# Will this change to a Trainium2 kernel pass its check?

The kernel runs 3 model parts in a row (wan, longf, mobilellm) on the 8 cores of one Trainium2 chip. It is written with Tile and Bass and kept as a source tree under src/, which a build step joins into one file. The check builds it, runs it in the instruction-level simulator with the race detector on, and compares the outputs with a reference. The source before the change passes.

## The change

~~~diff
--- a/src/common/consts.py
+++ b/src/common/consts.py
@@ -9,6 +9,7 @@
         Buf("ident", (128, 128), BF16, stages[0], last),
         Buf("turn", (128, 128), BF16, stages[0], last),
         Buf("ones", (128, 128), BF16, stages[0], last),
+        Buf("exact_ones", (8, 128), F32, stages[0], last),
         Buf("values", (128, 16), F32, stages[0], last),
     ]
 class Consts:
@@ -22,7 +23,9 @@
         self.stage = arena["tables"]
         fetch(ctx, nc.sync, "tables", [(self.stage[:], nc.inline_tensor(table, name="pair_tables")[:, :, :])], [self.stage])
         self.ident, self.turn, self.ones = arena["ident"], arena["turn"], arena["ones"]
+        self.exact_ones = arena["exact_ones"]
         nc.gpsimd.memset(self.ones[:], 1.0)
+        nc.gpsimd.memset(self.exact_ones[:], 1.0)
         self.nc, self.values, self.known = nc, arena["values"], {}
         self.exact = self.stage[:, 0, :]
     def cast(self):
--- a/src/wan/cross.py
+++ b/src/wan/cross.py
@@ -4,11 +4,9 @@
 from src.common.tables import LN_EXP
 from src.common.types import ACT, ALU, AXIS, F32
 from src.common.vectors import wide
-from src.wan.config import HEADS, KT, T
+from src.wan.config import KT
 from src.wan.proj import query_scale, row_sums
 S, TR, AV, ACC = (4, 5, 6, 7), (3,), (2,), (0, 1)
-def source_keys(ctx, xg, rk, j):
-    ctx.nc.vector.tensor_mul(ctx.arena["ck"][:, 2 * j:2 * j + 2, :], xg[:], rk[:].unsqueeze(1).broadcast_to([128, 2, T]))
 def queries(ctx, t, xb, cq, stat, stat_in):
     nc, a, vec = ctx.nc, ctx.arena, ctx.vecs["wan"]
     sq = a.next("csq")
--- a/src/wan/layer.py
+++ b/src/wan/layer.py
@@ -1,14 +1,15 @@
-from src.common.order import along, chain, drain, first
-from src.wan import attention, cross, ffn, ln1, mod, output, proj, reduce, start
+from src.common.order import along, chain, drain
+from src.wan import attention, cross, ffn, ln1, mod, proj, reduce, source, start
 from src.wan.config import HEADS, T
 from src.wan.proj import TURN
 def begin(ctx, fetch_more):
     a = ctx.arena
     start.inputs(ctx)
     ctx.stream.ahead(3)
+    start.source_vectors(ctx)
     start.vectors(ctx)
+    start.memory_rows(ctx)
     ctx.stream.ahead(6)
-    start.memory_rows(ctx)
     start.more_vectors(ctx)
     fetch_more()
     ctx.consts.cast()
@@ -25,6 +26,9 @@
     drain(part)
     sent = mod.post(ctx)
     start.products(ctx)
+    start.source_products(ctx)
+    drain(start.memory(ctx), source.project(ctx))
+    ctx.source_sent = source.send(ctx)
     start.rotary(ctx)
     ln1.residual(ctx, 1, res[1])
     mod.land(ctx, sent)
@@ -63,26 +67,12 @@
     ctx.q_sums = proj.row_sums(ctx, TURN, "q", sq, a["qstat"], a["qstat_in"], [slice(0, 128), slice(128, 256)])
     ctx.arrivals = [*ctx.net.forward(ctx.k_sent), *ctx.net.forward(ctx.v_sent)]
     yield
-def source_keys(ctx):
-    a, vec = ctx.arena, ctx.vecs["wan"]
-    start.more_products(ctx)
-    yield from start.memory(ctx)
-    sq, pairs = a.next("sq"), []
-    yield from proj.heads(ctx, "w_ck", lambda k: a["memT"][:, k, :], lambda i: a["gg"][:, i:i + 1], lambda i: a["bg"][:, 12 + i:13 + i],
-                          lambda i: vec.col("b_ck", i), sq, lambda j, xg: pairs.append(xg))
-    t = proj.post_key_sums(ctx, "mstat", sq, "mstat", "mstat_in")
-    yield
-    rk = a.next("rk")
-    proj.key_scale(ctx, "mstat", t, "mstat", "mstat_in", rk)
-    for j in range(3):
-        cross.source_keys(ctx, pairs[j], rk, j)
-    yield
-def source_values(ctx):
-    a = ctx.arena
-    yield from proj.values(ctx, "w_cv", lambda t, k: a["memT"][:, k, 128 * t:128 * t + 128], a["cv"])
 def before_attention(ctx, res):
     proj.query_scale(ctx, "q", ctx.q_sums, ctx.arena["qstat"], ctx.arena["qstat_in"], ctx.arena["rq"])
+    ctx.vecs["wan"].turn(TURN)
     yield
+    yield from source.finish(ctx, ctx.source_sent)
+    ctx.net.retire("source", ctx.nc.vector)
     mod.biases(ctx)
     for r in res:
         yield from reduce.add_bias(ctx, r, 0)
@@ -94,8 +84,7 @@
     for _ in range(HEADS + 2):
         next(k)
     drain(along(values(ctx), (k, 0, 1)), queries(ctx))
-    ck, cv = source_keys(ctx), source_values(ctx)
-    drain(along(ck, (before_attention(ctx, res), 2, 1), (prepare, 3, 1)))
+    drain(before_attention(ctx, res), prepare)
     ctx.stream.hold(net, ctx.arrivals[-1])
     for t in ctx.arrivals:
         net.land(t, nc.tensor)
@@ -104,7 +93,7 @@
     mix, xb, cq, stat, stat_in, rc = ([a.next(n) for _ in range(2)] for n in ("mixT", "xb", "cqT", "cstat", "cstat_in", "rc"))
     out = [reduce.attention_out(ctx, t, "w_o", mix[t], res[t], xb[t], 2, "in_o") for t in range(2)]
     query = [cross.queries(ctx, t, xb[t], cq[t], stat[t], stat_in[t]) for t in range(2)]
-    drain(along(attention.attend(ctx, k_tiles, v_rows, mix), (first(2, cv), 2, 0.5), (out[0], 9, 1), (cv, 12, 1)))
+    drain(along(attention.attend(ctx, k_tiles, v_rows, mix), (out[0], 9, 1)))
     for name in ("k_near", "k_far", "k_hop", "v_near", "v_far", "v_hop"):
         net.retire(name, nc.tensor)
     mix2, xb2 = [a.next("mixT") for _ in range(2)], [a.next("xb") for _ in range(2)]
--- a/src/wan/plan.py
+++ b/src/wan/plan.py
@@ -10,14 +10,17 @@
         Buf("b_vrows", (16, 128), BF16, s, s), Buf("b_vcols", (128, 16), F32, s, s),
         Buf("e_vrows", (24, 128), BF16, s, "w_mod"), Buf("e_vcols", (128, 24), F32, s, "w_q"),
         Buf("w_vrows", (96, 128), BF16, s, "w_mem"), Buf("w_vcols", (128, 96), F32, s, "w_down"),
-        Buf("bg", (128, 18), F32, s, "w_mem"), Buf("gg", (128, 6), F32, s, "w_mem"),
+        Buf("s_vrows", (8, 128), BF16, s, "w_mod"), Buf("s_vcols", (128, 8), F32, s, "w_mod"),
+        Buf("bg", (128, 12), F32, s, "w_q"), Buf("gg", (128, 2), F32, s, "w_mod"), Buf("bg_source", (128, 2), F32, s, "w_mod"),
         Buf("mod_own", (128, 9), F32, s, "w_mod"), Buf("mod_rows", (9, 128), F32, s, "w_mod"),
         Buf("mods_rows", (72, 128), F32, s, "w_mod"), Buf("mods", (128, 72), F32, s, "w_down"),
         Buf("mod_plus", (128, 2, KT), F32, s, "w_up"), Buf("mod_bias", (128, 3, KT), F32, s, "w_down"),
         Buf("x_rows", (128, 2, 1536), BF16, s, "w_mod"), Buf("n_rows", (128, 2, 1536), BF16, s, "w_mod"),
         Buf("bn", (128, 2, 3, 6), F32, s, s), Buf("mv", (128, 2, 2), F32, s, s),
         Buf("nT", (128, 2, KT, 128), BF16, s, "w_mod"),
-        Buf("mem_rows", (128, 2, 1536), BF16, s, "w_mem"), Buf("memT", (128, KT, MEM), BF16, "w_mem", "w_att"),
+        Buf("mem_rows", (128, 2, 1536), BF16, s, "w_mod"), Buf("memT", (128, KT, MEM), BF16, s, "w_mod"),
+        Buf("ck_part", (128, 2, MEM), BF16, s, "w_q"), Buf("cv_part", (128, 2, 192), BF16, s, "w_q"),
+        Buf("ck_sq", (128, 2, MEM), BF16, s, "w_mod"), Buf("ck_sum", (1, MEM), F32, s, "w_q"), Buf("ck_sums", (8, MEM), F32, s, "w_mem"),
         Buf("xres", (128, KT, 128), F32, s, "w_down", copies=2),
         Buf("hT", (128, 2, KT, 128), BF16, "w_mod", "w_q"),
         Buf("cs_rows", (128, 2, 2, 64), BF16, s, "w_mod"), Buf("cs_twice", (128, 2, 2, 128), BF16, s, "w_mod"),
@@ -25,10 +28,9 @@
         Buf("xg", (128, 2, T), BF16, "w_kv", "w_mem", copies=3), Buf("sq", (128, 6, T), BF16, "w_kv", "w_mem", copies=2),
         Buf("t1", (128, 2, T), F32, "w_kv", "w_mem", copies=2), Buf("t3", (128, 2, T), F32, "w_kv", "w_mem", copies=3),
         Buf("kstat", (128, T), F32, "w_kv", "w_q"), Buf("kstat_in", (128, T), F32, s, "w_kv"),
-        Buf("mstat", (128, T), F32, "w_mem", "w_mem"), Buf("mstat_in", (128, T), F32, s, "w_mem"),
         Buf("rk", (128, T), F32, "w_kv", "w_mem", copies=2),
         Buf("qstat", (128, 2), F32, s, "w_down"), Buf("qstat_in", (128, 2), F32, s, "w_down"), Buf("rq", (128, 2), F32, s, "w_down"),
-        Buf("ck", (128, 6, MEM), BF16, "w_mem", "w_ln2"), Buf("cv", (128, 2, 768), BF16, "w_mem", "w_ln2"),
+        Buf("ck", (128, 6, MEM), BF16, s, "w_ln2"), Buf("cv", (128, 2, 768), BF16, s, "w_ln2"),
         Buf("k_own", (128, 6, T), BF16, "w_kv", "w_att"), Buf("k_in", (128, 6, T), BF16, s, "w_att", copies=3),
         Buf("v_own", (128, 2, 768), BF16, "w_kv", "w_att"), Buf("v_in", (128, 2, 768), BF16, s, "w_att", copies=3),
         Buf("qT", (128, 6, T), BF16, "w_q", "w_att"),
@@ -58,7 +60,9 @@
         out.append(Load(f"{w}.{c}", ((0, 128, (12, n)), None, tall(ins["wan_" + w], slice(384 * c, 384 * c + n)))))
     for c in range(3):
         tall12("w_mod", c)
-    for w in ("w_k", "w_v", "w_q", "w_ck", "w_cv"):
+    out.append(Load("w_ckv", ((0, 128, (12, 192)), None, tall(ins["wan_w_ck"], slice(0, 192))),
+                    ((12 * 192, 128, (12, 192)), None, tall(ins["wan_w_cv"], slice(0, 192)))))
+    for w in ("w_k", "w_v", "w_q"):
         for c in range(2):
             tall12(w, c)
     for w in ("w_o", "w_cq", "w_co"):
--- /dev/null
+++ b/src/wan/source.py
@@ -0,0 +1,53 @@
+from src.common.exchange import RANKS, Send
+from src.common.matmul import accumulate
+from src.common.norms import rsqrt
+from src.common.types import ACT, F32
+from src.wan.config import D, EPS, KT, MEM
+ACC = (0, 1, 2, 3)
+COLS = 192
+def project(ctx):
+    nc, a, vec = ctx.nc, ctx.arena, ctx.vecs["source"]
+    mem, ck, cv, sq = a["memT"], a["ck_part"], a["cv_part"], a["ck_sq"]
+    wk, wv = ctx.stream.get("w_ckv", shape=(12, COLS)), ctx.stream.get("w_ckv", 12 * COLS, shape=(12, COLS))
+    for j, n in enumerate((128, 64)):
+        ps = ctx.banks.take(ACC, (128, MEM), F32)
+        accumulate(nc, ps[:n], [(wk[:, k, 128 * j:128 * j + n], mem[:, k, :]) for k in range(KT)])
+        nc.scalar.activation(ck[:n, j, :], ps[:n], ACT.Identity, bias=a["bg_source"][:n, j:j + 1], scale=a["gg"][:n, j:j + 1])
+        nc.scalar.activation(sq[:n, j, :], ps[:n], ACT.Square, bias=vec.col("b_ck", j)[:n])
+        yield
+    ps = ctx.banks.take(ACC, (1, MEM), F32)
+    accumulate(nc, ps[:], [(ctx.consts.ones[:n, 0:1], sq[:n, j, :]) for j, n in enumerate((128, 64))])
+    nc.vector.tensor_copy(a["ck_sum"][:], ps[:])
+    for t in range(2):
+        ps = ctx.banks.take(ACC, (128, COLS), F32)
+        accumulate(nc, ps[:], [(mem[:, k, 128 * t:128 * t + 128], wv[:, k, :]) for k in range(KT)])
+        nc.scalar.copy(cv[:, t, :], ps[:])
+        yield
+def send(ctx):
+    a = ctx.arena
+    ck, cv, sums = a["ck"], a["cv"], a["ck_sums"]
+    def table(r):
+        side, block = divmod(r, 4)
+        out = [Send(q, sums[r:r + 1, :], a["ck_sum"][:], 1) for q in range(RANKS)]
+        for g in range(4):
+            to = 2 * g + side
+            for j in range(3):
+                head, half = divmod(3 * block + j, 2)
+                rows = slice(64 * (j % 2), 64 * (j % 2) + 64)
+                out.append(Send(to, ck[64 * half:64 * half + 64, head, :], a["ck_part"][rows, j // 2, :], 4))
+            out += [Send(to, cv[:, t, COLS * block:COLS * block + COLS], a["cv_part"][:, t, :], 8) for t in range(2)]
+        return out
+    return ctx.net.post("source", table, [ck, cv, sums], [a["ck_part"], a["cv_part"], a["ck_sum"]])
+def finish(ctx, sent):
+    nc, a = ctx.nc, ctx.arena
+    ctx.net.land(sent, nc.vector)
+    ps = ctx.banks.take((3,), (128, MEM), F32)
+    nc.tensor.matmul(ps[:], ctx.consts.exact_ones[:RANKS, :], a["ck_sums"][:], start=True, stop=True)
+    rk = a.next("rk")
+    rsqrt(ctx, rk[:], ps[:], D, EPS)
+    yield
+    for j in range(3):
+        rows = a["ck"][:, 2 * j:2 * j + 2, :]
+        nc.vector.tensor_mul(rows, rows, rk[:].unsqueeze(1).broadcast_to([128, 2, MEM]))
+        yield
+
--- a/src/wan/specs.py
+++ b/src/wan/specs.py
@@ -2,10 +2,11 @@
 def specs():
     out = {"wan_x": (GROUP, None), "wan_cos": (GROUP, None), "wan_sin": (GROUP, None),
            "wan_w_mod": (None, ALL), "wan_b_mod": (ALL,)}
-    for n in ("q", "k", "v", "cq", "ck", "cv"):
+    for n in ("q", "k", "v", "cq"):
         out[f"wan_w_{n}"], out[f"wan_b_{n}"] = (None, SIDE), (SIDE,)
-    for n in ("qn", "kn", "cqn", "ckn"):
-        out[f"wan_g_{n}"] = (SIDE,)
+    out["wan_w_ck"] = out["wan_w_cv"] = (None, ALL)
+    out["wan_b_ck"] = out["wan_g_ckn"] = out["wan_g_cqn"] = (ALL,)
+    out["wan_b_cv"] = out["wan_g_qn"] = out["wan_g_kn"] = (SIDE,)
     out["wan_w_o"] = out["wan_w_co"] = out["wan_w_down"] = (SIDE, None)
     out["wan_w_up"], out["wan_b_up"] = (None, SIDE), (SIDE,)
     return out
--- a/src/wan/start.py
+++ b/src/wan/start.py
@@ -13,18 +13,20 @@
     ctx.vecs["early"] = Vectors(ctx, "e_", [(n, ctx.ins["wan_" + n]) for n in ("b_q", "b_k", "g_qn", "g_kn")], ctx.nc.scalar)
     a = ctx.arena
     fetch(ctx, ctx.nc.scalar, "cs", [(a["cs_rows"][:, i], ctx.ins[n].rearrange("(t p) e -> p t e", p=128)) for i, n in enumerate(("wan_cos", "wan_sin"))], [a["cs_rows"]])
+def source_vectors(ctx):
+    ctx.vecs["source"] = Vectors(ctx, "s_", [(n, ctx.ins["wan_" + n]) for n in ("b_ck", "g_ckn", "g_cqn")], ctx.nc.scalar)
 def more_vectors(ctx):
-    names = ["b_ck", "g_ckn", "g_cqn", "b_cq", "b_v", "b_cv", "b_o", "b_co", "b_down", "b_up"]
+    names = ["b_cq", "b_v", "b_cv", "b_o", "b_co", "b_down", "b_up"]
     ctx.vecs["wan"] = Vectors(ctx, "w_", [(n, ctx.ins["wan_" + n]) for n in names], ctx.nc.sync)
 def products(ctx):
     v = ctx.vecs["early"]
     v.turn(RING)
     ctx.nc.vector.tensor_mul(ctx.arena["bg"][:, 0:12], v.col("b_q", 0, 12), v.col("g_qn", 0, 12))
-def more_products(ctx):
-    nc, a, v = ctx.nc, ctx.arena, ctx.vecs["wan"]
+def source_products(ctx):
+    nc, a, v = ctx.nc, ctx.arena, ctx.vecs["source"]
     v.turn(RING)
-    nc.vector.tensor_mul(a["gg"][:], v.col("g_ckn", 0, 6), v.col("g_cqn", 0, 6))
-    nc.vector.tensor_mul(a["bg"][:, 12:18], v.col("b_ck", 0, 6), a["gg"][:])
+    nc.vector.tensor_mul(a["gg"][:], v.col("g_ckn", 0, 2), v.col("g_cqn", 0, 2))
+    nc.vector.tensor_mul(a["bg_source"][:], v.col("b_ck", 0, 2), a["gg"][:])
 def rotary(ctx):
     nc, a = ctx.nc, ctx.arena
     rows, twice = a["cs_rows"], a["cs_twice"]
~~~

## Review

The diff's new src/wan/source.py imports RANKS and Send from src/common/exchange.py and hands net.post a table with eight sum sends plus twenty tile sends, with fourth arguments 1, 4 and 8. What do post, land and retire do with semaphores, counts and readiness of the remote tiles?

~~~text
$ cat -n src/common/exchange.py | sed -n '1,80p'
1	from dataclasses import dataclass, field
2	from concourse.replica_groups import get_cc_xor_peer_info
3	N_ARMS = 128
4	RANKS = 8
5	GROUPS = (2, 4, 6)
6	@dataclass
7	class Send:
8	    to: int
9	    out: object
10	    src: object
11	    engines: int = 16
12	    def count(self, rank):
13	        return min(self.engines, 16 if (self.to ^ rank) < 4 else 8)
14	@dataclass
15	class Line:
16	    recv: object
17	    sent: object
18	    arrived: int = 0
19	    left: int = 0
20	@dataclass
21	class Transfer:
22	    line: Line
23	    arrive: int
24	    leave: int
25	    dsts: list
26	    srcs: list
27	def _mask(full, n):
28	    bits = [b for b in range(16) if full >> b & 1][:n]
29	    return sum(1 << b for b in bits)
30	class Net:
31	    def __init__(self, tc):
32	        self.tc, self.nc, self.open, self.shared = tc, tc.nc, {}, {}
33	        self.lines, self.turn, self.pairs = 0, 0, [[], []]
34	    def _peer(self, arm, rank, to, n):
35	        p = get_cc_xor_peer_info(arm.logical, rank ^ to, node_id_4=arm.node_id_4)
36	        return dict(pid=p.peer_pid, routing_id=p.peer_routing_id, dma_engine_mask=_mask(p.peer_dma_mask, n))
37	    def local(self, name):
38	        if name not in self.shared:
39	            self.shared[name] = self.tc.alloc_semaphore("net_" + name)
40	        return self.shared[name]
41	    def line(self, name):
42	        self.lines += 1
43	        return Line(*(self.tc.alloc_semaphore(f"{name}{self.lines}_{end}", fresh=True) for end in ("recv", "sent")))
44	    def post(self, name, table, dsts, srcs, after=None, line=None):
45	        nc = self.nc
46	        sends = {r: table(r) for r in range(RANKS)}
47	        arrive = {r: sum(s.count(q) for q in sends for s in sends[q] if s.to == r) for r in range(RANKS)}
48	        leave = {r: sum(s.count(r) for s in sends[r]) for r in range(RANKS)}
49	        line = line or self.line(name)
50	        all_in, all_out = max(arrive.values()), max(leave.values())
51	        line.arrived, line.left = line.arrived + all_in, line.left + all_out
52	        t = Transfer(line, line.arrived, line.left, dsts, srcs)
53	        posted = self.local("posted")
54	        with self.tc.tile_critical(done={(posted, 1): srcs + dsts}):
55	            if after is not None:
56	                nc.gpsimd.wait_ge(after.line.recv, after.arrive)
57	            for arm in nc.gpsimd.switch_core_id(n=N_ARMS):
58	                r = arm.logical % RANKS
59	                for s in sends[r]:
60	                    nc.gpsimd.remote_dma(s.out, s.src, remote_sem=line.recv, local_sem=line.sent, **self._peer(arm, r, s.to, s.count(r)))
61	                for sem, short in ((line.recv, all_in - arrive[r]), (line.sent, all_out - leave[r])):
62	                    if short:
63	                        nc.gpsimd.sem_inc(sem, short)
64	            nc.gpsimd.nop().then_inc(posted, 1)
65	        self.open[name] = t
66	        return t
67	    def land(self, t, engine):
68	        here = self.local(f"here_{engine.engine.name}")
69	        with self.tc.tile_critical(done={(here, 1): t.dsts}):
70	            engine.wait_ge(t.line.recv, t.arrive)
71	            engine.clobber_nop([engine.lower_ap(d if _is_ap(d) else d[:]) for d in t.dsts])
72	            engine.nop().then_inc(here, 1)
73	        t.dsts = []
74	    def retire(self, name, engine):
75	        t = self.open.pop(name)
76	        gone = self.local(f"gone_{engine.engine.name}")
77	        with self.tc.tile_critical(done={(gone, 1): t.srcs}):
78	            engine.wait_ge(t.line.sent, t.leave)
79	            engine.clobber_nop([engine.lower_ap(s if _is_ap(s) else s[:]) for s in t.srcs])
80	            engine.nop().then_inc(gone, 1)
~~~

Net.post (lines 44-66) sums the engine counts per rank and pads the shortfall, and makes srcs and dsts done only on posted; it has no wait for the receiver's memory, and after adds a wait on the poster's own recv semaphore for an earlier transfer. The diff moves ck to start at s through Buf and arena; how does src/common/arena.py place buffers, and when do two tiles share bytes?

~~~text
$ cat -n src/common/arena.py | sed -n '1,75p'
1	from dataclasses import dataclass
2	from concourse import bass, mybir
3	BANK = 2048
4	LIMIT = 212_800
5	@dataclass(frozen=True)
6	class Buf:
7	    name: str
8	    shape: tuple
9	    dtype: object
10	    first: str
11	    last: str
12	    copies: int = 1
13	    @property
14	    def slot_bytes(self):
15	        n = 1
16	        for d in self.shape[1:]:
17	            n *= d
18	        return -(-n * mybir.dt.size(self.dtype) // 32) * 32
19	    @property
20	    def bytes(self):
21	        return self.slot_bytes * self.copies
22	def place(bufs, stages):
23	    at = {s: i for i, s in enumerate(stages)}
24	    span = {b.name: (at[b.first], at[b.last]) for b in bufs}
25	    placed = {}
26	    for b in sorted(bufs, key=lambda b: -b.bytes * (1 + span[b.name][1] - span[b.name][0])):
27	        lo, hi = span[b.name]
28	        assert lo <= hi, b.name
29	        taken = sorted((placed[o.name], placed[o.name] + o.bytes) for o in bufs
30	                       if o.name in placed and span[o.name][0] <= hi and lo <= span[o.name][1])
31	        off = 0
32	        for a, z in taken:
33	            if off + b.bytes <= a:
34	                break
35	            off = max(off, z)
36	        assert off + b.bytes <= LIMIT, f"SBUF plan: no room for {b.name}"
37	        placed[b.name] = off
38	    return placed
39	class Arena:
40	    def __init__(self, pool, bufs, stages):
41	        self.pool, self.bufs = pool, {b.name: b for b in bufs}
42	        assert len(self.bufs) == len(bufs), "two buffers of one name"
43	        self.offsets, self.made, self.turn = place(bufs, stages), {}, {}
44	    def __getitem__(self, name):
45	        if name not in self.made:
46	            self.made[name] = self.next(name)
47	        return self.made[name]
48	    def next(self, name):
49	        b = self.bufs[name]
50	        turn = self.turn[name] = self.turn.get(name, -1) + 1
51	        off = self.offsets[name] + b.slot_bytes * (turn % b.copies)
52	        return self.pool.tile(list(b.shape), b.dtype, name=f"{name}_{turn}", offset=off)
53	class Banks:
54	    def __init__(self, pool):
55	        self.pool, self.turn, self.count = pool, {}, 0
56	    def take(self, ring, shape, dtype):
57	        turn = self.turn[ring] = self.turn.get(ring, -1) + 1
58	        self.count += 1
59	        bank = ring[turn % len(ring)]
60	        return self.pool.tile(list(shape), dtype, name=f"ps{self.count}", offset=bank * BANK)
~~~

The function place in src/common/arena.py packs by size times span and lets two Bufs share bytes only where their stage spans are disjoint, up to LIMIT 212_800; tiles of one Buf reuse its slots by turn % copies. So a new Buf's first and last decide which other Bufs may share its bytes. The consts.py hunk spans stages[0] to last. How does src/schedule.py order the stages, and what else precedes wan's first stage s?

~~~text
$ cat -n src/schedule.py | sed -n '1,60p'
1	from src.common import consts
2	from src.common.arena import Arena, Banks
3	from src.common.context import Ctx
4	from src.common.exchange import Net
5	from src.common.order import chain, drain
6	from src.common.rank0 import store
7	from src.common.stream import Stream, ring_buf
8	from src.common.tables import Tables
9	from src.common.types import BF16
10	from src.longf import handover as longf_handover
11	from src.longf import layer as longf
12	from src.longf import output as longf_output
13	from src.longf import plan as longf_plan
14	from src.longf import start as longf_start
15	from src.mobilellm import handover as mobilellm_handover
16	from src.mobilellm import layer as mobilellm
17	from src.mobilellm import plan as mobilellm_plan
18	from src.mobilellm import start as mobilellm_start
19	from src.wan import layer as wan
20	from src.wan import output as wan_output
21	from src.wan import plan as wan_plan
22	def run(tc, ins, outs, sbuf, psum):
23	    nc = tc.nc
24	    stages = wan_plan.STAGES + longf_plan.STAGES + mobilellm_plan.STAGES
25	    arena = Arena(sbuf, [ring_buf(stages), *consts.bufs(stages), *wan_plan.bufs(), *longf_plan.bufs(stages[0]), *mobilellm_plan.bufs(stages[0])], stages)
26	    ctx = Ctx(nc, tc, ins, outs, arena, Banks(psum))
27	    ctx.net, ctx.rank, ctx.tables = Net(tc), nc.partition_id(), Tables(nc)
28	    ctx.stream = Stream(tc, arena, wan_plan.loads(ins) + longf_plan.loads(ins) + mobilellm_plan.loads(ins))
29	    holds = [nc.dram_tensor(f"y{i}_hold", shape, BF16) for i, shape in enumerate(([1024, 1536], [640, 768]))]
30	    with tc.manual_schedule():
31	        ctx.consts = consts.Consts(ctx)
32	        handed = []
33	        wan.run(ctx, lambda: (longf_start.fetches(ctx), mobilellm_start.fetches(ctx)),
34	                chain(longf.prepare(ctx), mobilellm.prepare(ctx)), lambda: handed.append(longf_handover.send(ctx)))
35	        drain(wan_output.rows(ctx))
36	        y0 = wan_output.send(ctx, holds[0])
37	        longf.run(ctx, handed[0])
38	        longf_output.rows(ctx)
39	        h = mobilellm_handover.columns(ctx)
40	        mobilellm_handover.rows(ctx)
41	        y1 = longf_output.send(ctx, holds[1])
42	        def stores():
43	            ctx.stream.ahead(99)
44	            for i, t in enumerate((y0, y1)):
45	                ctx.net.land(t, nc.sync)
46	                store(ctx, outs[i][:, :], holds[i][:, :])
47	        mobilellm.run(ctx, h, stores)
48	        mobilellm.store_rows(ctx)
49	    for name in list(ctx.net.open):
50	        ctx.net.retire(name, nc.sync)
~~~

The plan.py hunks change Buf spans and the Load list around w_ckv. What are the whole set of wan Bufs, their stages and the order of Loads in src/wan/plan.py?

~~~text
$ cat -n src/wan/plan.py | sed -n '1,80p'
1	from src.common.arena import Buf
2	from src.common.stream import Load, tall
3	from src.common.types import BF16, F32
4	from src.wan.config import FF_OWN, KT, MEM, T, UP_TILES
5	STAGES = ["w_start", "w_mod", "w_kv", "w_q", "w_mem", "w_att", "w_cross", "w_ln2", "w_up", "w_down", "w_out"]
6	def bufs():
7	    s = "w_start"
8	    return [
9	        Buf("cond_rows", (12, 128), BF16, s, s), Buf("condT", (128, 12), BF16, s, s),
10	        Buf("b_vrows", (16, 128), BF16, s, s), Buf("b_vcols", (128, 16), F32, s, s),
11	        Buf("e_vrows", (24, 128), BF16, s, "w_mod"), Buf("e_vcols", (128, 24), F32, s, "w_q"),
12	        Buf("w_vrows", (96, 128), BF16, s, "w_mem"), Buf("w_vcols", (128, 96), F32, s, "w_down"),
13	        Buf("bg", (128, 18), F32, s, "w_mem"), Buf("gg", (128, 6), F32, s, "w_mem"),
14	        Buf("mod_own", (128, 9), F32, s, "w_mod"), Buf("mod_rows", (9, 128), F32, s, "w_mod"),
15	        Buf("mods_rows", (72, 128), F32, s, "w_mod"), Buf("mods", (128, 72), F32, s, "w_down"),
16	        Buf("mod_plus", (128, 2, KT), F32, s, "w_up"), Buf("mod_bias", (128, 3, KT), F32, s, "w_down"),
17	        Buf("x_rows", (128, 2, 1536), BF16, s, "w_mod"), Buf("n_rows", (128, 2, 1536), BF16, s, "w_mod"),
18	        Buf("bn", (128, 2, 3, 6), F32, s, s), Buf("mv", (128, 2, 2), F32, s, s),
19	        Buf("nT", (128, 2, KT, 128), BF16, s, "w_mod"),
20	        Buf("mem_rows", (128, 2, 1536), BF16, s, "w_mem"), Buf("memT", (128, KT, MEM), BF16, "w_mem", "w_att"),
21	        Buf("xres", (128, KT, 128), F32, s, "w_down", copies=2),
22	        Buf("hT", (128, 2, KT, 128), BF16, "w_mod", "w_q"),
23	        Buf("cs_rows", (128, 2, 2, 64), BF16, s, "w_mod"), Buf("cs_twice", (128, 2, 2, 128), BF16, s, "w_mod"),
24	        Buf("cosT", (128, T), F32, s, "w_q"), Buf("sinT", (128, T), F32, s, "w_q"),
25	        Buf("xg", (128, 2, T), BF16, "w_kv", "w_mem", copies=3), Buf("sq", (128, 6, T), BF16, "w_kv", "w_mem", copies=2),
26	        Buf("t1", (128, 2, T), F32, "w_kv", "w_mem", copies=2), Buf("t3", (128, 2, T), F32, "w_kv", "w_mem", copies=3),
27	        Buf("kstat", (128, T), F32, "w_kv", "w_q"), Buf("kstat_in", (128, T), F32, s, "w_kv"),
28	        Buf("mstat", (128, T), F32, "w_mem", "w_mem"), Buf("mstat_in", (128, T), F32, s, "w_mem"),
29	        Buf("rk", (128, T), F32, "w_kv", "w_mem", copies=2),
30	        Buf("qstat", (128, 2), F32, s, "w_down"), Buf("qstat_in", (128, 2), F32, s, "w_down"), Buf("rq", (128, 2), F32, s, "w_down"),
31	        Buf("ck", (128, 6, MEM), BF16, "w_mem", "w_ln2"), Buf("cv", (128, 2, 768), BF16, "w_mem", "w_ln2"),
32	        Buf("k_own", (128, 6, T), BF16, "w_kv", "w_att"), Buf("k_in", (128, 6, T), BF16, s, "w_att", copies=3),
33	        Buf("v_own", (128, 2, 768), BF16, "w_kv", "w_att"), Buf("v_in", (128, 2, 768), BF16, s, "w_att", copies=3),
34	        Buf("qT", (128, 6, T), BF16, "w_q", "w_att"),
35	        Buf("p", (128, 1024), BF16, "w_att", "w_ln2", copies=3),
36	        Buf("pT", (128, 8, 128), BF16, "w_att", "w_ln2", copies=2),
37	        Buf("st", (128, 8), F32, s, "w_down", copies=6),
38	        Buf("mixT", (128, 6, 128), BF16, "w_att", "w_up", copies=2),
39	        Buf("xa", (128, 4, 128), F32, "w_att", "w_up", copies=3),
40	        Buf("xb", (128, KT, 128), BF16, "w_att", "w_up", copies=2),
41	        Buf("part", (128, 4, 128), BF16, "w_att", "w_down", copies=6),
42	        Buf("in_o", (128, 4, 128), BF16, "w_q", "w_cross", copies=6),
43	        Buf("in_co", (128, 4, 128), BF16, "w_att", "w_up", copies=6),
44	        Buf("in_down", (128, 4, 128), BF16, "w_ln2", "w_down", copies=6),
45	        Buf("cqT", (128, 6, 128), BF16, "w_att", "w_ln2", copies=2), Buf("csq", (128, 6, 128), BF16, "w_att", "w_cross", copies=1),
46	        Buf("cstat", (128, 1), F32, s, "w_down", copies=2), Buf("cstat_in", (128, 1), F32, s, "w_down", copies=2),
47	        Buf("rc", (128, 1), F32, s, "w_down", copies=2),
48	        Buf("mean", (128, 128), F32, "w_ln2", "w_up", copies=2), Buf("rstd", (128, 128), F32, "w_ln2", "w_up", copies=2),
49	        Buf("cen", (128, KT, 128), BF16, "w_ln2", "w_up", copies=2), Buf("sq2", (128, KT, 128), BF16, "w_ln2", "w_up", copies=2),
50	        Buf("h2T", (128, 2, KT, 128), BF16, "w_ln2", "w_up"),
51	        Buf("hid", (128, UP_TILES, T), BF16, "w_up", "w_down"),
52	        Buf("x3T", (128, KT, T), BF16, "w_down", "w_out"), Buf("x3b", (128, 8, 6, 32), BF16, "w_down", "l_qkv"),
53	        Buf("y_rows", (128, 2, 1536), BF16, "w_out", "m_out"),
54	    ]
55	def loads(ins):
56	    out = []
57	    def tall12(w, c, n=384):
58	        out.append(Load(f"{w}.{c}", ((0, 128, (12, n)), None, tall(ins["wan_" + w], slice(384 * c, 384 * c + n)))))
59	    for c in range(3):
60	        tall12("w_mod", c)
61	    for w in ("w_k", "w_v", "w_q", "w_ck", "w_cv"):
62	        for c in range(2):
63	            tall12(w, c)
64	    for w in ("w_o", "w_cq", "w_co"):
65	        for c in range(2):
66	            if w == "w_cq":
67	                tall12(w, c)
68	            else:
69	                out.append(Load(f"{w}.{c}", ((0, 128, (6, 768)), None, tall(ins["wan_" + w], slice(768 * c, 768 * c + 768)))))
70	    for c in range(6):
71	        tall12("w_up", c, min(384, FF_OWN - 384 * c))
72	    down = ins["wan_w_down"]
73	    for c in range(6):
74	        cols = slice(256 * c, 256 * c + 256)
75	        out.append(Load(f"w_down.{c}", ((0, 128, (17, 256)), None, tall(down[0:17 * 128, :], cols)),
76	                        ((17 * 256, 64, (256,)), None, down[17 * 128:FF_OWN, cols])))
77	    return out
~~~

schedule.py shows wan's stages first, nothing before w_start; plan.py places ck, cv and ck_sums from w_start in the changed lists, and three Bufs end at w_q although their send retires in before_attention. What is the program order around begin, keys, queries and before_attention in src/wan/layer.py, which the diff edits?

~~~text
$ cat -n src/wan/layer.py | sed -n '1,80p'
1	from src.common.order import along, chain, drain, first
2	from src.wan import attention, cross, ffn, ln1, mod, output, proj, reduce, start
3	from src.wan.config import HEADS, T
4	from src.wan.proj import TURN
5	def begin(ctx, fetch_more):
6	    a = ctx.arena
7	    start.inputs(ctx)
8	    ctx.stream.ahead(3)
9	    start.vectors(ctx)
10	    ctx.stream.ahead(6)
11	    start.memory_rows(ctx)
12	    start.more_vectors(ctx)
13	    fetch_more()
14	    ctx.consts.cast()
15	    mod.activate(ctx)
16	    for t in range(2):
17	        ln1.stats(ctx, t)
18	    mod.condition(ctx)
19	    part = mod.own_part(ctx)
20	    for t in range(2):
21	        ln1.normalize(ctx, t)
22	        next(part)
23	    res = [a.next("xres") for _ in range(2)]
24	    ln1.residual(ctx, 0, res[0])
25	    drain(part)
26	    sent = mod.post(ctx)
27	    start.products(ctx)
28	    start.rotary(ctx)
29	    ln1.residual(ctx, 1, res[1])
30	    mod.land(ctx, sent)
31	    ln1.modulate(ctx)
32	    return res
33	def keys(ctx):
34	    a, nc, vec = ctx.arena, ctx.nc, ctx.vecs["early"]
35	    sq, sums = a.next("sq"), []
36	    def done(j, xg):
37	        t3 = a.next("t3")
38	        proj.rope(ctx, xg, lambda t1, t2: nc.vector.tensor_add(t3[:], t1[:], t2[:]))
39	        sums.append(t3)
40	    yield from proj.heads(ctx, "w_k", lambda k: a["hT"][:, :, k, :], lambda i: vec.col("g_kn", i), lambda i: a["bg"][:, 6 + i:7 + i],
41	                          lambda i: vec.col("b_k", i), sq, done)
42	    t = proj.post_key_sums(ctx, "kstat", sq, "kstat", "kstat_in")
43	    yield
44	    rk = a.next("rk")
45	    proj.key_scale(ctx, "kstat", t, "kstat", "kstat_in", rk)
46	    wide = rk[:].unsqueeze(1).broadcast_to([128, 2, T])
47	    for j in range(3):
48	        nc.vector.tensor_mul(a["k_own"][:, 2 * j:2 * j + 2, :], sums[j][:], wide)
49	    ctx.k_sent = ctx.net.gather("k", *ctx.k_in, a["k_own"])
50	    yield
51	def values(ctx):
52	    a = ctx.arena
53	    yield from proj.values(ctx, "w_v", lambda t, k: a["hT"][:, t, k, :], a["v_own"])
54	    ctx.v_sent = ctx.net.gather("v", *ctx.v_in, a["v_own"])
55	    yield
56	def queries(ctx):
57	    a, nc, vec = ctx.arena, ctx.nc, ctx.vecs["early"]
58	    sq = a.next("sq")
59	    def done(j, xg):
60	        proj.rope(ctx, xg, lambda t1, t2: nc.vector.tensor_add(a["qT"][:, 2 * j:2 * j + 2, :], t1[:], t2[:]))
61	    yield from proj.heads(ctx, "w_q", lambda k: a["hT"][:, :, k, :], lambda i: vec.col("g_qn", i), lambda i: a["bg"][:, i:i + 1],
62	                          lambda i: vec.col("b_q", i), sq, done)
63	    ctx.q_sums = proj.row_sums(ctx, TURN, "q", sq, a["qstat"], a["qstat_in"], [slice(0, 128), slice(128, 256)])
64	    ctx.arrivals = [*ctx.net.forward(ctx.k_sent), *ctx.net.forward(ctx.v_sent)]
65	    yield
66	def source_keys(ctx):
67	    a, vec = ctx.arena, ctx.vecs["wan"]
68	    start.more_products(ctx)
69	    yield from start.memory(ctx)
70	    sq, pairs = a.next("sq"), []
71	    yield from proj.heads(ctx, "w_ck", lambda k: a["memT"][:, k, :], lambda i: a["gg"][:, i:i + 1], lambda i: a["bg"][:, 12 + i:13 + i],
72	                          lambda i: vec.col("b_ck", i), sq, lambda j, xg: pairs.append(xg))
73	    t = proj.post_key_sums(ctx, "mstat", sq, "mstat", "mstat_in")
74	    yield
75	    rk = a.next("rk")
76	    proj.key_scale(ctx, "mstat", t, "mstat", "mstat_in", rk)
77	    for j in range(3):
78	        cross.source_keys(ctx, pairs[j], rk, j)
79	    yield
80	def source_values(ctx):
~~~

The plan.py hunk inserts Load w_ckv with two parts, and source.py calls stream.get twice on it. How does src/common/stream.py slot, order and release the ring of weights?

~~~text
$ cat -n src/common/stream.py | sed -n '1,75p'
1	from src.common.arena import Buf
2	from src.common.types import BF16
3	SLOT = 4608
4	SLOTS = 9
5	def ring_buf(stages):
6	    return Buf("ring", (128, SLOT), BF16, stages[0], stages[-1], copies=SLOTS)
7	class Load:
8	    def __init__(self, name, *parts):
9	        self.name, self.parts = name, parts
10	    def issue(self, tc, slot, sem):
11	        with tc.tile_critical(done={(sem, 16 * len(self.parts)): [slot]}):
12	            for where, cols, src in self.parts:
13	                dst = view(slot, *where)
14	                tc.nc.sync.dma_start(out=dst if cols is None else dst[:, :, cols], in_=src).then_inc(sem, 16)
15	class Stream:
16	    def __init__(self, tc, arena, loads):
17	        self.tc, self.arena, self.loads = tc, arena, list(loads)
18	        self.issued, self.slots = 0, {}
19	        self.sems = [tc.alloc_semaphore(f"ring{i}") for i in range(SLOTS)]
20	    def ahead(self, n=1):
21	        for _ in range(min(n, len(self.loads) - self.issued)):
22	            load, slot = self.loads[self.issued], self.arena.next("ring")
23	            load.issue(self.tc, slot, self.sems[self.issued % SLOTS])
24	            self.issued += 1
25	            self.slots[load.name] = slot
26	    def hold(self, net, t):
27	        here = net.local("held")
28	        with self.tc.tile_critical(done={(here, 1): []}):
29	            self.tc.nc.sync.wait_ge(t.line.recv, t.arrive)
30	            self.tc.nc.sync.nop().then_inc(here, 1)
31	    def get(self, name, off=0, parts=128, shape=None):
32	        while name not in self.slots:
33	            self.ahead()
34	        return view(self.slots[name], off, parts, shape)
35	def view(slot, off, parts, shape):
36	    n = 1
37	    for d in shape:
38	        n *= d
39	    assert off + n <= SLOT, (off, shape)
40	    flat = slot[0:parts, off:off + n]
41	    return flat if len(shape) == 1 else flat.rearrange("p (a b) -> p a b", a=shape[0])
42	def tall(src, cols):
43	    return src.rearrange("(k p) n -> p k n", p=128)[:, :, cols]
~~~

The start.py hunk makes Vectors with prefix s_ from b_ck, g_ckn and g_cqn, each an eighth under ALL. How are rows fetched, memory_rows and memory issued, and on which queues and banks, in src/wan/start.py?

~~~text
$ cat -n src/wan/start.py | sed -n '1,75p'
1	from src.common.fetch import fetch
2	from src.common.transpose import rows_to_cols
3	from src.common.vectors import Vectors
4	from src.wan.config import KT
5	RING = (4, 5, 6, 7)
6	def inputs(ctx):
7	    nc, a, ins = ctx.nc, ctx.arena, ctx.ins
8	    fetch(ctx, nc.sync, "cond", [(a["cond_rows"][:], ins["wan_cond"].rearrange("o (t p) -> (o t) p", p=128))], [a["cond_rows"]])
9	    x = a["x_rows"]
10	    fetch(ctx, nc.scalar, "x", [(x[:, t, :], ins["wan_x"][128 * t:128 * t + 128, :]) for t in range(2)], [x])
11	    ctx.vecs["b_mod"] = Vectors(ctx, "b_", [("b_mod", ins["wan_b_mod"])], nc.scalar)
12	def vectors(ctx):
13	    ctx.vecs["early"] = Vectors(ctx, "e_", [(n, ctx.ins["wan_" + n]) for n in ("b_q", "b_k", "g_qn", "g_kn")], ctx.nc.scalar)
14	    a = ctx.arena
15	    fetch(ctx, ctx.nc.scalar, "cs", [(a["cs_rows"][:, i], ctx.ins[n].rearrange("(t p) e -> p t e", p=128)) for i, n in enumerate(("wan_cos", "wan_sin"))], [a["cs_rows"]])
16	def more_vectors(ctx):
17	    names = ["b_ck", "g_ckn", "g_cqn", "b_cq", "b_v", "b_cv", "b_o", "b_co", "b_down", "b_up"]
18	    ctx.vecs["wan"] = Vectors(ctx, "w_", [(n, ctx.ins["wan_" + n]) for n in names], ctx.nc.sync)
19	def products(ctx):
20	    v = ctx.vecs["early"]
21	    v.turn(RING)
22	    ctx.nc.vector.tensor_mul(ctx.arena["bg"][:, 0:12], v.col("b_q", 0, 12), v.col("g_qn", 0, 12))
23	def more_products(ctx):
24	    nc, a, v = ctx.nc, ctx.arena, ctx.vecs["wan"]
25	    v.turn(RING)
26	    nc.vector.tensor_mul(a["gg"][:], v.col("g_ckn", 0, 6), v.col("g_cqn", 0, 6))
27	    nc.vector.tensor_mul(a["bg"][:, 12:18], v.col("b_ck", 0, 6), a["gg"][:])
28	def rotary(ctx):
29	    nc, a = ctx.nc, ctx.arena
30	    rows, twice = a["cs_rows"], a["cs_twice"]
31	    for i in range(2):
32	        dup = twice[:, i].rearrange("p t (e two) -> p t e two", two=2)
33	        nc.gpsimd.tensor_copy(dup, rows[:, i].unsqueeze(3).broadcast_to([128, 2, 64, 2]))
34	    for i in range(2):
35	        out = a[("cosT", "sinT")[i]]
36	        for t in range(2):
37	            rows_to_cols(ctx, RING, twice[:, i, t, :], 1, lambda k0, n, ps: nc.vector.tensor_copy(out[:, 128 * t:128 * t + 128], ps[:, 0, :]))
38	def memory_rows(ctx):
39	    rows = ctx.arena["mem_rows"]
40	    fetch(ctx, ctx.nc.sync, "mem", [(rows[:], ctx.ins["wan_mem"].rearrange("(t p) d -> p t d", p=128))], [rows])
41	def memory(ctx):
42	    nc, a = ctx.nc, ctx.arena
43	    for t in range(2):
44	        cols = a["memT"][:, :, 128 * t:128 * t + 128]
45	        rows_to_cols(ctx, RING, a["mem_rows"][:, t], KT, lambda k0, n, ps: nc.scalar.copy(cols[:, k0:k0 + n, :], ps[:, :, :]), 6)
46	        yield
~~~

With the s_ vectors 192 elements long if an eighth of 1536, the last row of 128 would be half filled. Does src/common/vectors.py, whose wide cross.py imports, fill or zero the rest and size s_vrows to 8 rows?

~~~text
$ cat -n src/common/vectors.py | sed -n '1,60p'
1	from src.common.fetch import fetch
2	from src.common.types import BF16
3	class Vectors:
4	    def __init__(self, ctx, prefix, vectors, engine):
5	        self.ctx, self.rows, self.cols, self.at, self.n = ctx, ctx.arena[prefix + "vrows"], ctx.arena[prefix + "vcols"], {}, 0
6	        pairs = []
7	        for name, v in vectors:
8	            size = v.shape[0]
9	            full, rest = divmod(size, 128)
10	            a = self.at[name] = self.n
11	            if full:
12	                pairs.append((self.rows[a:a + full, :], v[0:full * 128].rearrange("(t p) -> t p", p=128)))
13	            if rest:
14	                pairs.append((self.rows[a + full:a + full + 1, 0:rest], v[full * 128:size].rearrange("(t p) -> t p", t=1)))
15	            self.n += full + bool(rest)
16	        assert self.n <= 128, (prefix, self.n)
17	        ctx.nc.vector.memset(self.rows[:], 0.0)
18	        fetch(ctx, engine, prefix + "vec", pairs, [self.rows])
19	    def turn(self, ring):
20	        nc, n = self.ctx.nc, self.n
21	        ps = self.ctx.banks.take(ring, (128, 128), BF16)
22	        nc.tensor.transpose(ps[:, :n], self.rows[:n, :], self.ctx.consts.ident[:n, :n])
23	        nc.vector.tensor_copy(self.cols[:, :n], ps[:, :n])
24	    def col(self, name, i=0, n=1):
25	        a = self.at[name] + i
26	        return self.cols[:, a:a + n]
27	def wide(cols, n):
28	    return cols.unsqueeze(2).broadcast_to([cols.shape[0], cols.shape[1], n])
~~~

the diff's hunk in layer.py places project and send in begin before rotary and mod.land; stream.py fits w_ckv in one slot (24 x 192 = 4608); start.memory transposes on banks 4-7; vectors.py zeroes padding rows. From the diff's ALL, Send, stream and import hunks: which shard orders, self sends, ahead calls and leftover uses does src/ contain?

~~~text
$ grep -rnE '^ *\(?(ALL|SIDE|GROUP)\b.*=|\bALL\b.*(import|=)|\bfirst\(|[^a-z_]Send\(|\.ahead\(|g_cqn|"b_ck"|output\.[a-z]+\(ctx|\(HEADS|KT, T\]|a\["(gg|bg)"\]|"mstat|PartitionSpec|Mesh\(' src
src/wan/proj.py:8:    for i in range(HEADS):
src/wan/proj.py:37:    column_sums(ctx, ps[:], [sq[:, i, :] for i in range(HEADS)])
src/wan/proj.py:50:        accumulate(nc, ps[:, j:j + 1], [(sq[:, i, tok], ctx.consts.ones[:, 0:1]) for i in range(HEADS)])
src/wan/output.py:17:        return [Send(0, hold[T * g + 128 * t:T * g + 128 * t + 128, 768 * s:768 * s + 768],
src/wan/layer.py:8:    ctx.stream.ahead(3)
src/wan/layer.py:10:    ctx.stream.ahead(6)
src/wan/layer.py:40:    yield from proj.heads(ctx, "w_k", lambda k: a["hT"][:, :, k, :], lambda i: vec.col("g_kn", i), lambda i: a["bg"][:, 6 + i:7 + i],
src/wan/layer.py:61:    yield from proj.heads(ctx, "w_q", lambda k: a["hT"][:, :, k, :], lambda i: vec.col("g_qn", i), lambda i: a["bg"][:, i:i + 1],
src/wan/layer.py:71:    yield from proj.heads(ctx, "w_ck", lambda k: a["memT"][:, k, :], lambda i: a["gg"][:, i:i + 1], lambda i: a["bg"][:, 12 + i:13 + i],
src/wan/layer.py:72:                          lambda i: vec.col("b_ck", i), sq, lambda j, xg: pairs.append(xg))
src/wan/layer.py:73:    t = proj.post_key_sums(ctx, "mstat", sq, "mstat", "mstat_in")
src/wan/layer.py:76:    proj.key_scale(ctx, "mstat", t, "mstat", "mstat_in", rk)
src/wan/layer.py:94:    for _ in range(HEADS + 2):
src/wan/layer.py:107:    drain(along(attention.attend(ctx, k_tiles, v_rows, mix), (first(2, cv), 2, 0.5), (out[0], 9, 1), (cv, 12, 1)))
src/wan/start.py:17:    names = ["b_ck", "g_ckn", "g_cqn", "b_cq", "b_v", "b_cv", "b_o", "b_co", "b_down", "b_up"]
src/wan/start.py:22:    ctx.nc.vector.tensor_mul(ctx.arena["bg"][:, 0:12], v.col("b_q", 0, 12), v.col("g_qn", 0, 12))
src/wan/start.py:26:    nc.vector.tensor_mul(a["gg"][:], v.col("g_ckn", 0, 6), v.col("g_cqn", 0, 6))
src/wan/start.py:27:    nc.vector.tensor_mul(a["bg"][:, 12:18], v.col("b_ck", 0, 6), a["gg"][:])
src/wan/plan.py:28:        Buf("mstat", (128, T), F32, "w_mem", "w_mem"), Buf("mstat_in", (128, T), F32, s, "w_mem"),
src/wan/mod.py:33:    return ctx.net.post("mod", lambda r: [Send(q, dst[9 * r:9 * r + 9, :], src[:], 8) for q in range(RANKS)], [dst], [src])
src/wan/specs.py:1:SIDE, GROUP, ALL = "hbm", ("core_a", "core_b"), ("core_a", "core_b", "hbm")
src/mobilellm/handover.py:12:        return [Send(2 * to + s, dst[:, b:b + n], blocks[:, here:here + n]) for to, b, here, n in pieces(g, FROM, T, FIRST)]
src/mobilellm/handover.py:34:                out.append(Send(2 * to + s, dst[at:at + m], src[p:p + m, t, :], 8))
src/mobilellm/layer.py:19:        return [Send(0, hold[:, g, cols], y[:, cols], 8)]
src/mobilellm/attention.py:35:    yield from pipeline(HEADS, (0, scores), (1, weights), (2, turn), (3, sums))
src/mobilellm/specs.py:1:SIDE, GROUP = "hbm", ("core_a", "core_b")
src/mobilellm/qkv.py:31:        j, b = divmod(HEADS + i, 2)
src/mobilellm/qkv.py:34:    for i in range(HEADS):
src/schedule.py:35:        drain(wan_output.rows(ctx))
src/schedule.py:36:        y0 = wan_output.send(ctx, holds[0])
src/schedule.py:38:        longf_output.rows(ctx)
src/schedule.py:41:        y1 = longf_output.send(ctx, holds[1])
src/schedule.py:43:            ctx.stream.ahead(99)
src/common/stream.py:33:            self.ahead()
src/common/order.py:8:def first(n, stage):
src/common/exchange.py:82:        return self.post(name, lambda r: [Send(r ^ 1, dst[:], src[:])], [dst], [src], line=line)
src/common/exchange.py:90:        return (name, far, hop, self.post(name + "_near", lambda r: [Send(r ^ 2, near[:], src[:])], [near], [src]),
src/common/exchange.py:91:                self.post(name + "_far", lambda r: [Send(r ^ 4, far[:], src[:])], [far], [src]))
src/common/exchange.py:94:        hop_t = self.post(name + "_hop", lambda r: [Send(r ^ 2, hop[:], far[:])], [hop], [far], after=far_t)
src/common/exchange.py:97:        return self.post(name, lambda r: [Send(q, dst[:, r], src[:]) for q in range(RANKS)], [dst], [src])
(44 lines in all)
~~~

The layer.py hunk passes start.memory and source.project together to drain, and memT must be complete before project multiplies it. Does drain in src/common/order.py run its arguments one after the other or in turns?

~~~text
$ cat -n src/common/order.py | sed -n '1,45p'
1	def drain(*stages):
2	    for s in stages:
3	        for _ in s:
4	            pass
5	def chain(*stages):
6	    for s in stages:
7	        yield from s
8	def first(n, stage):
9	    for _ in range(n):
10	        next(stage, None)
11	        yield
12	def along(main, *lanes):
13	    owed = [0.0] * len(lanes)
14	    for step, _ in enumerate(main):
15	        for n, (stage, first, rate) in enumerate(lanes):
16	            if step >= first:
17	                owed[n] += rate
18	            while owed[n] >= 1.0:
19	                owed[n] -= 1.0
20	                next(stage, None)
21	        yield
22	    for stage, _, _ in lanes:
23	        yield from stage
24	def pipeline(n, *steps):
25	    for i in range(n + max(skew for skew, _ in steps)):
26	        for skew, work in steps:
27	            if 0 <= i - skew < n:
28	                work(i - skew)
29	        yield
~~~

drain runs its arguments in sequence, so memT is whole before project; ALL orders core_a, core_b, hbm, and mod.py line 33 already posts to each rank, itself included. The plan.py and consts.py hunks raise early stages under the limit: which other Bufs with later-layer stages share wan's stages in src/?

~~~text
$ grep -rnE 'Buf\(.*("[lm]_|, last|first|start|stages)' src
src/wan/plan.py:52:        Buf("x3T", (128, KT, T), BF16, "w_down", "w_out"), Buf("x3b", (128, 8, 6, 32), BF16, "w_down", "l_qkv"),
src/wan/plan.py:53:        Buf("y_rows", (128, 2, 1536), BF16, "w_out", "m_out"),
src/mobilellm/plan.py:8:        Buf("m_vrows", (18, 128), BF16, start, "w_mem"), Buf("m_vcols", (128, 18), F32, start, "m_norm"),
src/mobilellm/plan.py:9:        Buf("m_edge", (128, 3), F32, start, "w_mem"), Buf("m_mask", (128, KEYS), BF16, start, "m_att"),
src/mobilellm/plan.py:10:        Buf("m_cs", (128, 2, 32), BF16, start, "m_qkv"),
src/mobilellm/plan.py:11:        Buf("l_yb", (128, 5, 6, 32), BF16, "l_out", "m_att"),
src/mobilellm/plan.py:12:        Buf("m_in", (128, 4, 6, 32), BF16, "w_kv", "m_in"), Buf("m_rows", (128, SEEN), BF16, "w_kv", "m_o"),
src/mobilellm/plan.py:13:        Buf("m_sq", (128, 4, 6, 32), BF16, "m_in", "m_in"), Buf("m_rstd", (128, T), F32, "m_in", "m_in"),
src/mobilellm/plan.py:14:        Buf("m_u", (128, 6, T), BF16, "m_in", "m_in"), Buf("m_hT", (128, KT, T), BF16, "m_in", "m_ff"),
src/mobilellm/plan.py:15:        Buf("m_t1", (128, 12, 64), F32, "m_qkv", "m_qkv"), Buf("m_t2", (128, 12, 64), F32, "m_qkv", "m_qkv"),
src/mobilellm/plan.py:16:        Buf("m_qk", (128, 12, 64), BF16, "m_qkv", "m_qkv"),
src/mobilellm/plan.py:17:        Buf("m_q", (128, HEADS, T), BF16, start, "m_att"),
src/mobilellm/plan.py:18:        Buf("m_kv", (128, KV_WIDTH), BF16, start, "m_att"), Buf("m_kv_in", (128, KV_WIDTH), BF16, "w_kv", "m_att", copies=3),
src/mobilellm/plan.py:19:        Buf("m_p", (128, KEYS), BF16, "m_att", "m_att", copies=3), Buf("m_pT", (128, 4, 3, T), BF16, "m_att", "m_att", copies=2),
src/mobilellm/plan.py:20:        Buf("m_st", (128, 4), F32, "m_att", "m_att", copies=6),
src/mobilellm/plan.py:21:        Buf("m_mix", (128, 5, T), BF16, "m_att", "m_o"),
src/mobilellm/plan.py:22:        Buf("m_part", (128, 1, 384), BF16, "m_o", "m_down", copies=3),
src/mobilellm/plan.py:23:        Buf("m_in_o", (128, 1, 384), BF16, "l_down", "m_o", copies=3), Buf("m_in_d", (128, 1, 384), BF16, "m_o", "m_down", copies=3),
src/mobilellm/plan.py:24:        Buf("m_x1", (128, D), F32, "m_o", "m_out"), Buf("m_n", (128, D), BF16, "m_norm", "m_norm"),
src/mobilellm/plan.py:25:        Buf("m_ss", (128, 2), F32, "m_norm", "m_norm"),
src/mobilellm/plan.py:26:        Buf("m_gate", (128, 4, T), BF16, "m_ff", "m_ff", copies=2), Buf("m_hid", (128, FF_TILES, T), BF16, "m_ff", "m_down"),
src/mobilellm/plan.py:27:        Buf("m_y", (128, D), BF16, "m_out", "m_out"), Buf("m_hold", (128, 4, D), BF16, "m_att", "m_out"),
src/common/stream.py:6:    return Buf("ring", (128, SLOT), BF16, stages[0], stages[-1], copies=SLOTS)
src/common/consts.py:8:        Buf("tables", (128, 2, 128), F32, stages[0], stages[1]),
src/common/consts.py:9:        Buf("ident", (128, 128), BF16, stages[0], last),
src/common/consts.py:10:        Buf("turn", (128, 128), BF16, stages[0], last),
src/common/consts.py:11:        Buf("ones", (128, 128), BF16, stages[0], last),
src/common/consts.py:12:        Buf("values", (128, 16), F32, stages[0], last),
src/longf/plan.py:8:        Buf("l_vrows", (64, 128), BF16, start, "w_mem"), Buf("l_vcols", (128, 64), F32, start, "l_out"),
src/longf/plan.py:9:        Buf("l_edge", (128, 2), F32, start, "w_mem"), Buf("l_mask", (TILE, 2, WINDOW), BF16, start, "l_att"),
src/longf/plan.py:10:        Buf("l_in", (128, 5, KT, 32), BF16, "w_kv", "l_in"), Buf("l_x", (128, KT, T), BF16, "l_in", "l_o"),
src/longf/plan.py:11:        Buf("l_q", (128, HEADS, T), BF16, start, "l_att"),
src/longf/plan.py:12:        Buf("l_k", (128, 3, T), BF16, "l_qkv", "l_att"), Buf("l_v", (TILE, 2, 384), BF16, "l_qkv", "l_att"),
src/longf/plan.py:13:        Buf("l_k_in", (128, 2, 3, T), BF16, "w_kv", "l_att"), Buf("l_v_in", (TILE, 2, 2, 384), BF16, "w_kv", "l_att"),
src/longf/plan.py:14:        Buf("l_p", (TILE, WINDOW), BF16, "l_att", "l_att", copies=3), Buf("l_pT", (TILE, 5, TILE), BF16, "l_att", "l_att", copies=3),
src/longf/plan.py:15:        Buf("l_st", (TILE, 4), F32, "l_att", "l_att", copies=6),
src/longf/plan.py:16:        Buf("l_mix", (128, 3, T), BF16, "l_att", "l_o"),
src/longf/plan.py:17:        Buf("l_part", (128, 3, T), BF16, "l_o", "l_down", copies=2),
src/longf/plan.py:18:        Buf("l_in_o", (128, 3, T), BF16, "w_down", "l_o", copies=2), Buf("l_in_d", (128, 3, T), BF16, "l_o", "l_down", copies=2),
src/longf/plan.py:19:        Buf("l_z", (128, KT, T), F32, "l_o", "l_out"), Buf("l_zb", (128, KT, T), BF16, "l_o", "l_out"),
(44 lines in all)
~~~

Later-layer Bufs that begin in wan are at start, w_kv or w_down; they were listed with no early write shown. layer.py's hunk moves the wan vectors' turn into before_attention, and source.py calls rsqrt with D and EPS. Where are rsqrt, EPS, rk, vecs wan and turn used in src/, and does any reader precede the turn?

~~~text
$ grep -rnE 'rsqrt\(|vecs\["wan"\]|\.turn\(|\bEPS\b|"rk"|MEM\b.* = |def accumulate|def land|^TURN|exact\b.*matmul|col\("b_(v|cv)"' src
src/wan/proj.py:4:from src.wan.config import D, EPS, HEADS, KT, SCALE, T
src/wan/proj.py:45:    rsqrt(ctx, out[:], out[:], D, EPS)
src/wan/proj.py:58:    rsqrt(ctx, out[:], out[:], D, EPS, factor=SCALE)
src/wan/cross.py:13:    nc, a, vec = ctx.nc, ctx.arena, ctx.vecs["wan"]
src/wan/cross.py:31:    nc, a, vec = ctx.nc, ctx.arena, ctx.vecs["wan"]
src/wan/cross.py:62:            nc.vector.tensor_add(mix[:, 4 * g:4 * g + n, :], out[g][:, 0:n, :], wide(vec.col("b_cv", 4 * g, n), 128))
src/wan/config.py:2:D, T, MEM = 1536, 256, 256
src/wan/config.py:8:EPS = 1e-6
src/wan/layer.py:44:    rk = a.next("rk")
src/wan/layer.py:67:    a, vec = ctx.arena, ctx.vecs["wan"]
src/wan/layer.py:75:    rk = a.next("rk")
src/wan/start.py:18:    ctx.vecs["wan"] = Vectors(ctx, "w_", [(n, ctx.ins["wan_" + n]) for n in names], ctx.nc.sync)
src/wan/start.py:21:    v.turn(RING)
src/wan/start.py:24:    nc, a, v = ctx.nc, ctx.arena, ctx.vecs["wan"]
src/wan/start.py:25:    v.turn(RING)
src/wan/plan.py:29:        Buf("rk", (128, T), F32, "w_kv", "w_mem", copies=2),
src/wan/mod.py:12:    ctx.vecs["b_mod"].turn(RING)
src/wan/mod.py:34:def land(ctx, t):
src/wan/mod.py:43:    nc, a, vec = ctx.nc, ctx.arena, ctx.vecs["wan"]
src/wan/attention.py:9:    nc, a, vec = ctx.nc, ctx.arena, ctx.vecs["wan"]
src/wan/attention.py:31:            nc.vector.tensor_add(mix[t][:, 4 * g:4 * g + j + 1, :], out[g][:, 0:j + 1, :], wide(vec.col("b_v", 4 * g, j + 1), 128))
src/wan/ffn.py:7:from src.wan.config import D, EPS, FF_OWN, KT, T, UP_TILES
src/wan/ffn.py:25:    rsqrt(ctx, rstd[:], ps[:], D, EPS)
src/wan/ffn.py:34:    nc, vec, hid, h = ctx.nc, ctx.vecs["wan"], ctx.arena["hid"], ctx.arena["h2T"]
src/wan/ln1.py:4:from src.wan.config import EPS, KT
src/wan/ln1.py:8:    row_stats(ctx, ctx.arena["mv"][:, t, :], ctx.arena["bn"][:, t], ctx.arena["x_rows"][:, t, :], EPS)
src/mobilellm/handover.py:5:from src.mobilellm.config import D, EPS, KT, T
src/mobilellm/handover.py:18:    rsqrt(ctx, rstd[:], ps[:], D, EPS)
src/mobilellm/config.py:6:EPS = 1e-6
src/mobilellm/layer.py:8:    ctx.vecs["mobilellm"].turn((4, 5, 6, 7))
src/mobilellm/sublayer.py:7:from src.mobilellm.config import D, EPS, FF_TILES, KT, SEEN, T
src/mobilellm/sublayer.py:32:    rsqrt(ctx, ss[:, 1:2], ss[:, 0:1], D, EPS)
src/common/matmul.py:1:def accumulate(nc, out, pairs):
src/common/layernorm.py:14:    rsqrt(ctx, rstd[:], ps[:], count, eps)
src/common/exchange.py:67:    def land(self, t, engine):
src/common/norms.py:4:def rsqrt(ctx, out, sums, count, eps, factor=1.0):
src/common/norms.py:19:    rsqrt(ctx, out[:, 1:2], out[:, 1:2], 1, eps)
src/longf/config.py:6:EPS = 1e-5
src/longf/layer.py:5:    ctx.vecs["longf"].turn((4, 5, 6, 7))
src/longf/sublayer.py:8:from src.longf.config import D, EPS, FF_TILES, KT, T
(42 lines in all)
~~~

The last grep answers that rsqrt takes (out, sums, count, eps), called elsewhere with a ps and D, EPS; the wan vectors are named in mod.py, attention.py, cross.py and ffn.py, and the turn now precedes mod.biases in before_attention; the full bodies were not read. Which outcome does the check give on the changed kernel?

## Verdict

1. The change projects an eighth of the source keys and values per rank in begin, then exchanges them.
2. Counts: a rank receives 8 sums at 1, plus four senders (those whose r // 4 equals the receiver's rank % 2) of 3x4 + 2x8 = 28, so 8 + 112 = 120; it sends 8 + 4x28 = 120. post (exchange.py 46-63) adds any shortfall, and its line is fresh, so no other increments reach it. Closed.
3. Shards: ALL is core_a, core_b, hbm and SIDE is hbm (specs.py 1). Rank r holds columns 192r; divmod(r, 4) and 2g+side match. Closed.
4. Remote overwrite: ck, cv and ck_sums own their bytes from w_start (arena.py 22-38; schedule.py 24 starts there). land precedes their readers. ck_part, cv_part and ck_sum end at w_q, and no changed wan Buf starts at w_mem; retire precedes w_att. Peers' later writes into reused bytes are likely ordered by the later exchanges; not fully read.
5. Order: drain is sequential (order.py 1-4), so memT is complete before project. The post follows mod.post and waits on no peer, so vector's wait in finish likely forms no cycle.
6. Ring: 24x192 = 4608 fills SLOT exactly; nine loads are issued ahead and w_ckv is consumed before w_k. Closed.
7. Vectors zero their padding (vectors.py 17). Closed.
8. SBUF weighs most: early stages grow, but w_att, likely the old peak, loses memT (6144 bytes) and gains exact_ones (512). Packing was not computed in full, so this stays open, likely fitting.

Forecast: passes.

## The check

~~~text
tile_stack_wan_longf_mobilellm.py: 52 modules, 1778 lines
Relative error of output 0 in the simulator: 2.441e-03
Relative error of output 1 in the simulator: 4.992e-03
Relative error of output 2 in the simulator: 5.871e-03
1 passed
~~~

## What the pass rests on

The check printed 1 passed with three relative errors below 6e-03. The safety likely rests most on the wait for 120 arrivals in land, reached from finish in src/wan/source.py. What does the library say raises SemaphoreRace or RaceCondition when such a wait asks for fewer increments?

~~~text
$ grep -rnE 'SemaphoreRace|RaceCondition|semaphore race|race detect' lib/concourse
(library or docs, not printed)
~~~

The answer of the library search beside this one is still to be stated. finish in src/wan/source.py calls land on vector with the Transfer that send returned. Which lines in src/wan/source.py carry land and post, so that a patch can copy whole lines occurring once?

~~~text
$ grep -rnE 'land|post|sent|clobber' src/wan/source.py
40:    return ctx.net.post("source", table, [ck, cv, sums], [a["ck_part"], a["cv_part"], a["ck_sum"]])
41:def finish(ctx, sent):
43:    ctx.net.land(sent, nc.vector)
~~~

The search pointed to lib/concourse/race_detector.pyi lines 41-42, where SemaphoreRace is a kind of RaceCondition; source.py lines 41-43 hold finish and the land. What do the docstrings around those lines say of a wait that part of the arrivals can satisfy?

~~~text
$ cat -n lib/concourse/race_detector.pyi | sed -n '36,115p'
(library or docs, not printed)
~~~

The first part of race_detector.pyi beside this read remains to be stated. What do lines 116-190 say of waits, remote deliveries and increments in any order?

~~~text
$ cat -n lib/concourse/race_detector.pyi | sed -n '116,195p'
(library or docs, not printed)
~~~

The stub lines name SemaphoreRace and RaceCondition but did not show how a partly met wait is judged. source.py lines 41-43 give the place for a one-increment change. Does a wait for 119 of the 120 arrivals fail, and under which name?

land in src/common/exchange.py line 70 makes vector wait for every arrival: eight sums at 1 and four senders at 28 give 120. That count orders all remote writes to ck, cv and ck_sums before the matmul, the multiply and cross attention. With 119, a sum send counted at 1 can still be out when the wait is met, so different sets of increments can meet it and not every write is proved to have landed. The kernel should then be stopped by the race detector, likely at the wait as a semaphore race, although the bytes may well have arrived.

~~~diff
--- a/src/wan/source.py
+++ b/src/wan/source.py
@@ -40,6 +40,7 @@
     return ctx.net.post("source", table, [ck, cv, sums], [a["ck_part"], a["cv_part"], a["ck_sum"]])
 def finish(ctx, sent):
     nc, a = ctx.nc, ctx.arena
+    sent.arrive -= 1
     ctx.net.land(sent, nc.vector)
     ps = ctx.banks.take((3,), (128, MEM), F32)
     nc.tensor.matmul(ps[:], ctx.consts.exact_ones[:RANKS, :], a["ck_sums"][:], start=True, stop=True)
~~~

The build succeeds and the run stops with SemaphoreRace from the race detector on the recv semaphore of the source line, at the vector wait for 119, because different increments can meet it.

~~~text
tile_stack_wan_longf_mobilellm.py: 52 modules, 1779 lines
E   concourse.bass_interp.WorkerRaceCondition: Worker process crashed during simulation: 1 (exit code 1), 3 (exit code 1), 4 (exit code 1), 5 (exit code 1), 6 (exit code 1)
E   Worker 1 raised bass_rust.SemaphoreRace: DVE (I-7995) waits for semaphore $127 source2_recv >= 119, which can be met by core 0 (I-1868) (incremented it to 1), core 0 (I-1876) (incremented it to 5), core 0 (I-1877) (incremented it to 9), core 0 (I-1878) (incremented it to 13), core 0 (I-1879) (incremented it to 21), core 0 (I-1880) (incremented it to 29), core 4 (I-1810) (incremented it to 30), core 7 (I-1781) (incremented it to 31), core 5 (I-1839) (incremented it to 32), core 6 (I-1752) (incremented it to 33), core 2 (I-1926) (incremented it to 34), core 1 (I-1897) (incremented it to 35), core 2 (I-1934) (incremented it to 39), core 1 (I-1905) (incremented it to 43), core 2 (I-1935) (incremented it to 47), core 2 (I-1936) (incremented it to 51), core 1 (I-1906) (incremented it to 55), core 2 (I-1937) (incremented it to 63), core 1 (I-1907) (incremented it to 67), core 2 (I-1938) (incremented it to 75), core 1 (I-1908) (incremented it to 83), core 1 (I-1909) (incremented it to 91), core 3 (I-1955) (incremented it to 92), core 3 (I-1963) (incremented it to 96), core 3 (I-1964) (in
E   (The other workers' errors are in this exception's `raised`, and on stderr.)
1 failed
~~~

## Why

In src/common/exchange.py, Net.post adds up the increments due at each rank and pads any shortfall, and Net.land waits on recv for the full sum. For the new transfer of ck, cv and ck_sums that sum is 8 + 4 x 28 = 120, and finish in src/wan/source.py lands it on vector before the matmul reads ck_sums. The changed kernel passed; with the wait lowered to 119, worker 1 raised SemaphoreRace on source2_recv, listing increments from several cores that could meet it. That run bears out the count alone: the early placement of ck and cv, the SBUF packing and the order of later peer writes were not isolated. In these runs, a land that waited for the whole count summed by post held, and one that waited for a single increment less failed.

Read before the verdict: src/common/exchange.py:1-80, src/common/arena.py:1-75, src/schedule.py:1-60, src/wan/plan.py:1-80, src/wan/layer.py:1-80, src/common/stream.py:1-75, src/wan/start.py:1-75, src/common/vectors.py:1-60, src/common/order.py:1-45.
